# Will this change to a Trainium2 kernel pass its check?

The kernel runs 3 model parts in a row (gptneo, yuan, nllbd) on the 8 cores of one Trainium2 chip. It is written with Tile and Bass and kept as a source tree under src/, which a build step joins into one file. The check builds it, runs it in the instruction-level simulator with the race detector on, and compares the outputs with a reference. The source before the change passes.

## The change

~~~diff
--- a/src/common/arena.py
+++ b/src/common/arena.py
@@ -120,7 +120,7 @@
     "n_rowp": (6, (512,), F32),
     **{f"n_memp{c}": ((4, 5, 7)[c], (8, 128), BF) for c in range(3)},
     "n_memk": (5, (384,), F32),
-    "n_memv": (7, (3, 128), F32),
+    "n_memv": (6, (3, 128), F32),
     "n_y": (7, (128,), F32),
     "warm": (5, (512,), F32),
 }
--- a/src/common/warm.py
+++ b/src/common/warm.py
@@ -1,5 +1,8 @@
+from src.common.arena import PSUM
+from src.common.types import F32
 def run(core, n, bank, data):
     pe, mem = core.nc.tensor, core.mem
+    out = mem.in_bank(PSUM[bank][0], (512,), F32)
     for _ in range(n):
-        pe.matmul(mem[bank], mem["ident"], data, start=True, stop=True)
+        pe.matmul(out, mem["ident"], data, start=True, stop=True)
 
--- a/src/nllbd/prepare.py
+++ b/src/nllbd/prepare.py
@@ -10,7 +10,7 @@
         pe.wait_ge(sem[RING_NAMES[load % RING]], 16 * (load // RING + 1))
     pe.wait_ge(sem["y_mix"], 2)
     pe.wait_ge(sem["n_rowe"], 2 * i + j)
-    pe.wait_ge(sem["n_meme"], 5)
+    pe.wait_ge(sem["n_meme"], (4, 4, 5)[i])
     at = first(ROWS, VECTORS[i][j])
     for r in range(8):
         vec = mem["vec_bf"][:, at + r : at + r + 1].to_broadcast([128, 128])
--- a/src/nllbd/sources.py
+++ b/src/nllbd/sources.py
@@ -27,6 +27,7 @@
     pe, act, mem, sem = core.nc.tensor, core.nc.scalar, core.mem, core.sem
     pe.wait_ge(sem[RING_NAMES[W_CV % RING]], 16 * (W_CV // RING + 1))
     pe.wait_ge(sem["n_meme"], 4)
+    pe.wait_ge(sem["n_rowe"], 4)
     at = first(WIDTHS, "nllbd_b_cv")
     for c in range(3):
         for r in range(8):
--- a/src/schedule.py
+++ b/src/schedule.py
@@ -11,7 +11,7 @@
 def run(core):
     gptneo.load_input(core)
     vectors.load(core)
-    sync = core.nc.sync
+    mem, sync = core.mem, core.nc.sync
     stream.issue(core, sync, gptneo.stream(core), gptneo.UP)
     stream.issue(core, sync, yuan.stream(core, sync.partition_id(), nllbd.sources(core), nllbd.projections(core)), gptneo.END)
     consts.build(core)
@@ -28,14 +28,14 @@
     reduce.run(core)
     output.residual(core, pid)
     keys.transpose(core, range(8, 16))
+    warm.run(core, 8, "y_sc0", mem["y_k0"][:, 0, :])
     project.run(core)
     rotary.turn(core)
     rotary.flip(core)
-    rotary.expand(core, 0)
-    scores.new(core)
     for n in range(16, 32):
         scores.cached(core, 0, [2 * n - 32, 2 * n - 31])
         keys.transpose(core, [n])
+    scores.new(core)
     rotary.expand(core, 1)
     softmax.run(core, 0)
     scores.cached(core, 1, range(16))
@@ -43,7 +43,6 @@
     sources.flip(core)
     scores.cached(core, 1, range(16, 32))
     sources.keys(core)
-    sources.values(core)
     values.run(core, 0, range(2))
     softmax.run(core, 1)
     values.close(core, 0)
@@ -70,16 +69,17 @@
     norms.send(core, 1, mem["n_x"], mem["n_x_bf"])
     residual.keep(core, 0)
     stream.issue(core, core.nc.scalar, nllbd.late(core, "c"), nllbd.W_CO)
-    prepare.row(core, 2, 0)
+    sources.values(core)
     norms.project(core, 1)
     attend.queries(core, 1)
     attend.run(core, 1)
-    prepare.row(core, 2, 1)
+    prepare.row(core, 2, 0)
     warm.run(core, 1, "warm", w)
     residual.add(core, 1)
     norms.send(core, 2, mem["n_x"], mem["n_x_bf"])
     residual.keep(core, 1)
-    warm.run(core, 10, "warm", w)
+    prepare.row(core, 2, 1)
+    warm.run(core, 3, "warm", w)
     norms.project(core, 2)
     ffn.run(core)
     output.spread(core)
--- a/src/yuan/plan.py
+++ b/src/yuan/plan.py
@@ -1,6 +1,6 @@
 import concourse.bass as bass
 from src.gptneo.plan import END
-SEMS = ["y_kt", "y_kta", "y_ktv", "y_norm", "y_tp", "y_hTa", "y_hTv", "y_proj", "y_rot", "y_qkv", "y_q", "y_qe", "y_sn", "y_sc"]
+SEMS = ["y_kt", "y_kta", "y_ktv", "y_norm", "y_tp", "y_hTa", "y_hTv", "y_proj", "y_rot", "y_qkv", "y_q", "y_qm", "y_qe", "y_sn", "y_sc"]
 SEMS += ["y_qx", "y_soft", "y_exp", "y_dg", "y_pv", "y_pn", "y_mx", "y_mix", "y_out", "y_y1", "y_res"]
 SLOTS = ["y_mixes", "y_y1_all"]
 K0, W_QKV, K1, V0 = (END + i for i in (1, 3, 6, 8))
--- a/src/yuan/project.py
+++ b/src/yuan/project.py
@@ -8,14 +8,14 @@
     nc, mem, sem = core.nc, core.mem, core.sem
     pe, act, dve, pool = nc.tensor, nc.scalar, nc.vector, nc.gpsimd
     y0, y0T, small, w = mem["y0"].rearrange("p r n -> p (r n)"), mem["y_y0T"], mem["small"], mem["y_w_qkv"]
+    pe.wait_ge(sem["g_y0_all"], ARRIVED)
+    flip.blocks(core, y0, y0T, mem["vec"][:, first(ROWS, "yuan_g_a") :][:, 0:16], None, "y_tp", "y_hTa", "y_hTv")
     act.wait_ge(sem["g_y0_all"], ARRIVED)
     act.activation(mem["y_sq"], y0, ACT.Square, accum_out=small[:, 0:1]).then_inc(sem["y_norm"], 1)
     dve.wait_ge(sem["y_norm"], 1)
     dve.tensor_scalar(small[:, 1:2], small[:, 0:1], 1.0 / 2048, 1e-6, ALU.mult, ALU.add).then_inc(sem["y_norm"], 1)
     pool.wait_ge(sem["y_norm"], 2)
     pool.tensor_tensor(small[:, 2:3], small[:, 1:2], mem["half"], ALU.pow).then_inc(sem["y_norm"], 1)
-    pe.wait_ge(sem["g_y0_all"], ARRIVED)
-    flip.blocks(core, y0, y0T, mem["vec"][:, first(ROWS, "yuan_g_a") :][:, 0:16], None, "y_tp", "y_hTa", "y_hTv")
     for i in (W_QKV, W_QKV + 1):
         pe.wait_ge(sem[RING_NAMES[i % RING]], 16 * (i // RING + 1))
     pe.wait_ge(sem["g_y0"], 1)
--- a/src/yuan/rotary.py
+++ b/src/yuan/rotary.py
@@ -21,7 +21,7 @@
     act.activation(out[:, 4:6, :].rearrange("p a b -> p (a b)"), mem["y_v"], ACT.Copy, scale=r).then_inc(sem["y_qkv"], 1)
 def flip(core):
     nc, mem, sem = core.nc, core.mem, core.sem
-    pe, act, dve = nc.tensor, nc.scalar, nc.vector
+    pe, dve = nc.tensor, nc.vector
     tp = mem["y_tp"]
     pe.wait_ge(sem["y_qkv"], 2)
     pe.wait_ge(sem["y_hTv"], 2)
@@ -29,15 +29,19 @@
         i = pe.transpose(tp[:, b, :], mem["y_qkv"][:, b, :], mem["ident"])
     i.then_inc(sem["y_q"], 1)
     dve.wait_ge(sem["y_q"], 1)
-    for b, name in ((0, "y_qm"), (2, "y_km")):
-        rows = tp[:, b : b + 2, :].rearrange("p h (s g l) -> p s l h g", s=2, l=2)
-        for s in range(2):
-            dve.tensor_copy(mem[name][:, s].rearrange("p (l h g) -> p l h g", l=2, h=2), rows[:, s])
+    rearranged(core, 0, "y_qm").then_inc(sem["y_qm"], 1)
+    expand(core, 0)
+    rearranged(core, 2, "y_km")
     dve.tensor_copy(mem["y_vT"], tp[:, 4:6, :]).then_inc(sem["y_qe"], 1)
+def rearranged(core, b, name):
+    rows = core.mem["y_tp"][:, b : b + 2, :].rearrange("p h (s g l) -> p s l h g", s=2, l=2)
+    for s in range(2):
+        i = core.nc.vector.tensor_copy(core.mem[name][:, s].rearrange("p (l h g) -> p l h g", l=2, h=2), rows[:, s])
+    return i
 def expand(core, s):
     dve, mem, sem = core.nc.vector, core.mem, core.sem
     qx = mem["y_qx"].rearrange("p g m -> p (g m)")
-    dve.wait_ge(sem["y_qe"], 1)
+    dve.wait_ge(sem["y_qm"], 1)
     if s == 0:
         dve.wait_ge(sem["zeros"], 1)
     else:
~~~

## Review

This look opens the arena to find where the PSUM entries such as n_memv, n_rowp, n_y and warm are placed.

~~~text
$ cat -n src/common/arena.py | sed -n '60,139p'
60	    "y2": (R1 + 27 * KB, (8, 128), BF),
61	    "n_hidT": (R1 + 29 * KB, (4, 128), BF),
62	    "n_x": (R1 + 30 * KB, (128,), F32),
63	    "n_x_bf": (R1 + 30 * KB + 512, (128,), BF),
64	    "n_x_lo": (R1 + 30 * KB + 768, (128,), BF),
65	    "n_y2_own": (R1 + 31 * KB, (128,), BF),
66	    "n_qT": (R1 + 31 * KB + 256, (128,), BF),
67	    "n_kT": (R1 + 31 * KB + 512, (128,), BF),
68	    "n_mix_own": (R1 + 31 * KB + 768, (128,), BF),
69	    "n_pay": (R4 + 28 * KB, (140,), BF),
70	    "n_ckT": (R4 + 29 * KB, (384,), BF),
71	    "n_cv": (R4 + 30 * KB, (3, 128), BF),
72	}
73	KEPT = {
74	    "y0": (R8 + 22 * KB, (8, 256), BF),
75	    "y1": (R8 + 26 * KB, (8, 256), BF),
76	    "brow": (R8 + 30 * KB, (3072,), BF),
77	    "y0_own": (R8 + 36 * KB, (256,), BF),
78	    "y_mix_own": (R8 + 36 * KB + 512, (2, 128), BF),
79	    "y1_own": (R8 + 37 * KB, (256,), BF),
80	    "y0_res": (R8 + 37 * KB + 512, (2, 128), BF),
81	    "x_own": (R8 + 38 * KB, (256,), BF),
82	    "vrow": (R8 + 38 * KB + 512, (128,), BF),
83	    "mask": (R8 + 38 * KB + 768, (128,), BF),
84	    "ident": (R8 + 39 * KB, (128,), BF),
85	    "ones": (R8 + 39 * KB + 256, (128,), BF),
86	    "cs": (R8 + 39 * KB + 512, (2, 64), BF),
87	    "vec": (R8 + 40 * KB, (96,), F32),
88	    "vec_bf": (R8 + 40 * KB + 384, (96,), BF),
89	    "small": (R8 + 40 * KB + 576, (40,), F32),
90	    "half": (R8 + 40 * KB + 736, (1,), F32),
91	    "gown": (R8 + 40 * KB + 768, (3,), F32),
92	}
93	SBUF = REGIONS | GPTNEO | YUAN | NLLBD | KEPT
94	PSUM = {
95	    "vec_p": (7, (96,), BF),
96	    "cs_p": (7, (128,), F32),
97	    **{f"t{i}": (i, (4, 128), BF) for i in range(4)},
98	    **{f"g_dn{i}": (i, (2, 256), F32) for i in range(4)},
99	    **{f"g_up{i}": (4 + i, (4, 128), F32) for i in range(2)},
100	    "g_y0": (6, (256,), F32),
101	    **{f"y_kt{i}": ((4, 5, 7)[i], (2, 512), BF) for i in range(3)},
102	    "y_qk": (6, (4, 2, 64), F32),
103	    "y_v": (0, (256,), F32),
104	    "y_tp": (1, (6, 128), BF),
105	    "y_sn": (1, (2, 128), F32),
106	    "y_pn": (1, (128,), F32),
107	    **{f"y_sc{i}": (2 + i, (4, 4, 32), F32) for i in range(2)},
108	    **{f"y_mx{i}": ((0, 6)[i], (128,), F32) for i in range(2)},
109	    **{f"y_y1{c}": ((2, 5)[c], (128,), F32) for c in range(2)},
110	    "n_u0": (0, (256,), F32),
111	    "n_u1": (4, (256,), F32),
112	    "n_mx": (0, (128,), F32),
113	    "n_payp": (1, (128,), BF),
114	    "n_qp": (1, (128,), BF),
115	    "n_kp": (5, (128,), BF),
116	    **{f"n_htp{c}": ((1, 5)[c], (2, 128), BF) for c in range(2)},
117	    **{f"n_sc{h}": (2 + h, (384,), F32) for h in range(2)},
118	    **{f"n_dn{h}": (2 + h, (512,), F32) for h in range(2)},
119	    **{f"n_pt{h}": (4 + h, (3, 128), BF) for h in range(2)},
120	    "n_rowp": (6, (512,), F32),
121	    **{f"n_memp{c}": ((4, 5, 7)[c], (8, 128), BF) for c in range(3)},
122	    "n_memk": (5, (384,), F32),
123	    "n_memv": (7, (3, 128), F32),
124	    "n_y": (7, (128,), F32),
125	    "warm": (5, (512,), F32),
126	}
~~~

The lines gave each PSUM bank: n_memv moves from bank 7 to bank 6, which y_qk, y_mx1, g_y0 and n_rowp also name. This look asks in which order the changed calls stand in the schedule.

~~~text
$ cat -n src/schedule.py | sed -n '1,80p'
1	from src.common import consts, exchange, stream, vectors, warm
2	from src.gptneo import down, norm, reduce, up
3	from src.gptneo import plan as gptneo
4	from src.nllbd import attend, ffn, prepare, residual, sources
5	from src.nllbd import norm as norms
6	from src.nllbd import plan as nllbd
7	from src.yuan import keys, output, project, rotary, scores, softmax, values
8	from src.yuan import plan as yuan
9	SEMS = consts.NAMES + stream.RING_NAMES + vectors.NAMES + gptneo.SEMS + yuan.SEMS + nllbd.SEMS
10	SLOTS = exchange.SLOTS + gptneo.SLOTS + yuan.SLOTS + nllbd.SLOTS
11	def run(core):
12	    gptneo.load_input(core)
13	    vectors.load(core)
14	    sync = core.nc.sync
15	    stream.issue(core, sync, gptneo.stream(core), gptneo.UP)
16	    stream.issue(core, sync, yuan.stream(core, sync.partition_id(), nllbd.sources(core), nllbd.projections(core)), gptneo.END)
17	    consts.build(core)
18	    pid = core.nc.gpsimd.partition_id()
19	    norm.run(core)
20	    gptneo.own_input(core, pid)
21	    vectors.own_gains(core, pid)
22	    consts.build_late(core)
23	    up.run(core)
24	    vectors.spread_turns(core)
25	    down.run(core)
26	    reduce.send_parts(core)
27	    keys.transpose(core, range(0, 8))
28	    reduce.run(core)
29	    output.residual(core, pid)
30	    keys.transpose(core, range(8, 16))
31	    project.run(core)
32	    rotary.turn(core)
33	    rotary.flip(core)
34	    rotary.expand(core, 0)
35	    scores.new(core)
36	    for n in range(16, 32):
37	        scores.cached(core, 0, [2 * n - 32, 2 * n - 31])
38	        keys.transpose(core, [n])
39	    rotary.expand(core, 1)
40	    softmax.run(core, 0)
41	    scores.cached(core, 1, range(16))
42	    softmax.new_value(core, 0)
43	    sources.flip(core)
44	    scores.cached(core, 1, range(16, 32))
45	    sources.keys(core)
46	    sources.values(core)
47	    values.run(core, 0, range(2))
48	    softmax.run(core, 1)
49	    values.close(core, 0)
50	    softmax.new_value(core, 1)
51	    values.run(core, 1, range(3))
52	    values.close(core, 1)
53	    values.send(core)
54	    prepare.row(core, 0, 0)
55	    warm.run(core, 3, "warm", core.mem["y_v1"][:, 0, :])
56	    output.run(core, 0)
57	    norms.send(core, 0, core.mem["y1_own"][:, 0:128], core.mem["y1_own"][:, 0:128])
58	def decode(core):
59	    mem = core.mem
60	    w = mem["n_w_qkv"].rearrange("p r n -> p (r n)")[:, 0:512]
61	    stream.issue(core, core.nc.scalar, nllbd.late(core, "a"), nllbd.W_O)
62	    prepare.row(core, 0, 1)
63	    norms.project(core, 0)
64	    attend.queries(core, 0)
65	    attend.run(core, 0)
66	    prepare.row(core, 1, 0)
67	    prepare.row(core, 1, 1)
68	    output.run(core, 1)
69	    residual.add(core, 0)
70	    norms.send(core, 1, mem["n_x"], mem["n_x_bf"])
71	    residual.keep(core, 0)
72	    stream.issue(core, core.nc.scalar, nllbd.late(core, "c"), nllbd.W_CO)
73	    prepare.row(core, 2, 0)
74	    norms.project(core, 1)
75	    attend.queries(core, 1)
76	    attend.run(core, 1)
77	    prepare.row(core, 2, 1)
78	    warm.run(core, 1, "warm", w)
79	    residual.add(core, 1)
80	    norms.send(core, 2, mem["n_x"], mem["n_x_bf"])
~~~

This look asks how flip, expand and the normalised activations in rotary.py use y_tp, y_qm, y_km and y_qx before the change.

~~~text
$ cat -n src/yuan/rotary.py | sed -n '1,60p'
1	from src.common.types import ACT, ALU
2	def turn(core):
3	    nc, mem, sem = core.nc, core.mem, core.sem
4	    act, dve = nc.scalar, nc.vector
5	    qk, t1, t2, r = mem["y_qk"], mem["y_t1"], mem["y_t2"], mem["small"][:, 2:3]
6	    out = mem["y_qkv"]
7	    turned = out[:, 0:4, :].rearrange("p a (b c) -> p a b c", b=2)
8	    cos = mem["cs"][:, 0:1, :].to_broadcast([128, 8, 64])
9	    sin = mem["cs"][:, 1:2, :].to_broadcast([128, 4, 64])
10	    dve.wait_ge(sem["vec"], 5)
11	    dve.wait_ge(sem["y_norm"], 3)
12	    dve.wait_ge(sem["y_proj"], 1)
13	    dve.scalar_tensor_tensor(t1.rearrange("p a b c -> p (a b) c"), qk.rearrange("p a b c -> p (a b) c"), r, cos, ALU.mult, ALU.mult)
14	    dve.scalar_tensor_tensor(t2[:, :, 0, :], qk[:, :, 1, :], r, sin, ALU.mult, ALU.mult)
15	    dve.scalar_tensor_tensor(t2[:, :, 1, :], qk[:, :, 0, :], r, sin, ALU.mult, ALU.mult).then_inc(sem["y_rot"], 1)
16	    dve.wait_ge(sem["y_rot"], 1)
17	    dve.tensor_tensor(turned[:, :, 0, :], t1[:, :, 0, :], t2[:, :, 0, :], ALU.subtract)
18	    dve.tensor_tensor(turned[:, :, 1, :], t1[:, :, 1, :], t2[:, :, 1, :], ALU.add).then_inc(sem["y_qkv"], 1)
19	    act.wait_ge(sem["y_norm"], 3)
20	    act.wait_ge(sem["y_proj"], 2)
21	    act.activation(out[:, 4:6, :].rearrange("p a b -> p (a b)"), mem["y_v"], ACT.Copy, scale=r).then_inc(sem["y_qkv"], 1)
22	def flip(core):
23	    nc, mem, sem = core.nc, core.mem, core.sem
24	    pe, act, dve = nc.tensor, nc.scalar, nc.vector
25	    tp = mem["y_tp"]
26	    pe.wait_ge(sem["y_qkv"], 2)
27	    pe.wait_ge(sem["y_hTv"], 2)
28	    for b in range(6):
29	        i = pe.transpose(tp[:, b, :], mem["y_qkv"][:, b, :], mem["ident"])
30	    i.then_inc(sem["y_q"], 1)
31	    dve.wait_ge(sem["y_q"], 1)
32	    for b, name in ((0, "y_qm"), (2, "y_km")):
33	        rows = tp[:, b : b + 2, :].rearrange("p h (s g l) -> p s l h g", s=2, l=2)
34	        for s in range(2):
35	            dve.tensor_copy(mem[name][:, s].rearrange("p (l h g) -> p l h g", l=2, h=2), rows[:, s])
36	    dve.tensor_copy(mem["y_vT"], tp[:, 4:6, :]).then_inc(sem["y_qe"], 1)
37	def expand(core, s):
38	    dve, mem, sem = core.nc.vector, core.mem, core.sem
39	    qx = mem["y_qx"].rearrange("p g m -> p (g m)")
40	    dve.wait_ge(sem["y_qe"], 1)
41	    if s == 0:
42	        dve.wait_ge(sem["zeros"], 1)
43	    else:
44	        dve.wait_ge(sem["y_sc"], 32)
45	    for i in range(4):
46	        x = dve.tensor_copy(qx[:, 32 * i :: 129][:, 0:32], mem["y_qm"][:, s, 32 * i : 32 * i + 32])
47	    x.then_inc(sem["y_qx"], 1)
~~~

The changed values call is moved behind several others. This look asks what sources.py waits for and increments in its flip, keys and values parts, and which tiles each writes.

~~~text
$ cat -n src/nllbd/sources.py | sed -n '1,60p'
1	from src.common.stream import RING, RING_NAMES
2	from src.common.vectors import WIDTHS, first
3	from src.nllbd.plan import MEM, W_CK, W_CV
4	def flip(core):
5	    pe, act, mem, sem = core.nc.tensor, core.nc.scalar, core.mem, core.sem
6	    pe.wait_ge(sem[RING_NAMES[MEM % RING]], 16 * (MEM // RING + 1))
7	    pe.wait_ge(sem["y_kta"], 11)
8	    pe.wait_ge(sem["y_ktv"], 21)
9	    act.wait_ge(sem["y_sc"], 32)
10	    for c in range(3):
11	        for r in range(8):
12	            x = pe.transpose(mem[f"n_memp{c}"][:, r, :], mem["n_mem"][:, c, r::8], mem["ident"])
13	        x.then_inc(sem["n_mem"], 1)
14	        act.wait_ge(sem["n_mem"], c + 1)
15	        act.copy(mem["n_memT"][:, :, c, :], mem[f"n_memp{c}"]).then_inc(sem["n_meme"], 1)
16	def keys(core):
17	    pe, act, mem, sem = core.nc.tensor, core.nc.scalar, core.mem, core.sem
18	    pe.wait_ge(sem[RING_NAMES[W_CK % RING]], 16 * (W_CK // RING + 1))
19	    pe.wait_ge(sem["n_meme"], 3)
20	    for r in range(8):
21	        pe.matmul(mem["n_memk"], mem["n_w_ck"][:, r, :], mem["n_memT"][:, r].rearrange("p c t -> p (c t)"), start=r == 0, stop=False)
22	    at = first(WIDTHS, "nllbd_b_ck")
23	    pe.matmul(mem["n_memk"], mem["brow"][0:1, at : at + 128], mem["ones"][0:1, 0:1].to_broadcast([1, 384]), start=False, stop=True).then_inc(sem["n_mem"], 1)
24	    act.wait_ge(sem["n_mem"], 4)
25	    act.copy(mem["n_ckT"], mem["n_memk"]).then_inc(sem["n_meme"], 1)
26	def values(core):
27	    pe, act, mem, sem = core.nc.tensor, core.nc.scalar, core.mem, core.sem
28	    pe.wait_ge(sem[RING_NAMES[W_CV % RING]], 16 * (W_CV // RING + 1))
29	    pe.wait_ge(sem["n_meme"], 4)
30	    at = first(WIDTHS, "nllbd_b_cv")
31	    for c in range(3):
32	        for r in range(8):
33	            pe.matmul(mem["n_memv"][:, c, :], mem["n_memT"][:, r, c, :], mem["n_w_cv"][:, r, :], start=c == 0 and r == 0, stop=False, skip_group_check=True)
34	        x = pe.matmul(mem["n_memv"][:, c, :], mem["ones"][0:1, :], mem["brow"][0:1, at : at + 128], start=False, stop=True, skip_group_check=True)
35	    x.then_inc(sem["n_mem"], 1)
36	    act.wait_ge(sem["n_mem"], 5)
37	    act.copy(mem["n_cv"], mem["n_memv"]).then_inc(sem["n_meme"], 1)
~~~

The change replaces the n_meme wait in prepare.py by a tuple indexed with i. This look asks what follows that wait, and which increments of n_rowe the row function makes.

~~~text
$ cat -n src/nllbd/prepare.py | sed -n '1,60p'
1	from src.common.stream import RING, RING_NAMES
2	from src.common.vectors import ROWS, WIDTHS, first
3	from src.nllbd.plan import BIAS, COL, SITES, W_CQ, W_QKV, W_UP, WIDTH
4	VECTORS = [(f"nllbd_g_{s}", f"nllbd_b_{s}") for s in SITES]
5	def row(core, i, j):
6	    pe, act, mem, sem = core.nc.tensor, core.nc.scalar, core.mem, core.sem
7	    site = SITES[i]
8	    w, ps, cols = mem[("n_w_qkv", "n_w_cq", "n_w_up")[i]], mem["n_rowp"][:, : WIDTH[site]], slice(COL[site], COL[site] + WIDTH[site])
9	    for load in (range(W_QKV, W_QKV + 3), [W_CQ], [W_UP])[i]:
10	        pe.wait_ge(sem[RING_NAMES[load % RING]], 16 * (load // RING + 1))
11	    pe.wait_ge(sem["y_mix"], 2)
12	    pe.wait_ge(sem["n_rowe"], 2 * i + j)
13	    pe.wait_ge(sem["n_meme"], 5)
14	    at = first(ROWS, VECTORS[i][j])
15	    for r in range(8):
16	        vec = mem["vec_bf"][:, at + r : at + r + 1].to_broadcast([128, 128])
17	        x = pe.matmul(ps, vec, w[:, r, :], start=r == 0, stop=r == 7 and j == 0)
18	    if j == 1:
19	        b = first(WIDTHS, BIAS[site])
20	        x = pe.matmul(ps, mem["ones"][0:1, :], mem["brow"][0:1, b : b + WIDTH[site]], start=False, stop=True)
21	    x.then_inc(sem["n_rows"], 1)
22	    act.wait_ge(sem["n_rows"], 2 * i + j + 1)
23	    act.copy(mem["n_rows"][:, j, cols], ps).then_inc(sem["n_rowe"], 1)
~~~

The lines showed that row 1,0 and row 1,1 would now wait for n_meme 4, and row 2,0 for 5 after sources.values. Hazards now named: warm in bank 2 against its earlier readers, n_memv against n_rowp in bank 6, y_qx against scores, and y_tp bank 1 against y_sn. The arena put y_sn in bank 1 with y_tp, and y_sc0 in bank 2. This look asks what scores.new and scores.cached wait for and write, because scores.new is moved behind the cached scores of round 0.

~~~text
$ cat -n src/yuan/scores.py | sed -n '1,60p'
1	from src.yuan.keys import emptied_by_dve
2	def cached(core, s, groups):
3	    pe, mem, sem = core.nc.tensor, core.mem, core.sem
4	    acc = mem[f"y_sc{s}"].rearrange("p j i c -> p (j i c)")
5	    if groups[0] == 0:
6	        pe.wait_ge(sem["y_qx"], s + 1)
7	    for g in groups:
8	        n = 16 * s + g // 2
9	        if g % 2 == 0:
10	            if n % 3 == 1:
11	                pe.wait_ge(sem["y_kta"], n // 3 + 1)
12	            else:
13	                pe.wait_ge(sem["y_ktv"], emptied_by_dve(n))
14	        pe.matmul(acc, mem["y_qx"][:, g, :], mem[f"y_k{s}"][:, g, :], start=g == 0, stop=g == 31).then_inc(sem["y_sc"], 1)
15	def new(core):
16	    pe, mem, sem = core.nc.tensor, core.mem, core.sem
17	    pe.wait_ge(sem["y_qe"], 1)
18	    for s in range(2):
19	        i = pe.matmul(mem["y_sn"][:, s, :], mem["y_qm"][:, s, :], mem["y_km"][:, s, :], start=True, stop=True)
20	    i.then_inc(sem["y_sn"], 1)
~~~

The schedule runs keys.transpose before and between the cached scores. This look asks which banks, waits and increments it uses, and which wait covers y_k0.

~~~text
$ cat -n src/yuan/keys.py | sed -n '1,60p'
1	from src.common.stream import RING, RING_NAMES
2	from src.yuan.plan import K0, K1
3	def emptied_by_dve(n):
4	    return 2 * (n // 3) + (1 if n % 3 == 0 else 2)
5	def transpose(core, banks):
6	    nc, mem, sem = core.nc, core.mem, core.sem
7	    pe, act, dve = nc.tensor, nc.scalar, nc.vector
8	    for n in banks:
9	        if n % 8 == 0:
10	            i = K0 + n // 8 if n < 16 else K1 + n // 8 - 2
11	            pe.wait_ge(sem[RING_NAMES[i % RING]], 16 * (i // RING + 1))
12	        if n >= 3:
13	            if n % 3 == 1:
14	                pe.wait_ge(sem["y_kta"], n // 3)
15	            else:
16	                pe.wait_ge(sem["y_ktv"], emptied_by_dve(n - 3))
17	        elif n == 2:
18	            pe.wait_ge(sem["vec"], 5)
19	        ps = mem[f"y_kt{n % 3}"]
20	        for g in (2 * n, 2 * n + 1):
21	            for j in range(4):
22	                at = slice(128 * j, 128 * j + 128)
23	                i = pe.transpose(ps[:, g % 2, at], mem[f"y_k{g // 32}"][:, g % 32, at], mem["ident"])
24	        i.then_inc(sem["y_kt"], 1)
25	        out = mem[f"y_k{n // 16}"][:, 2 * n % 32 : 2 * n % 32 + 2, :]
26	        eng = act if n % 3 == 1 else dve
27	        eng.wait_ge(sem["y_kt"], n + 1)
28	        if n % 3 == 1:
29	            act.copy(out, ps).then_inc(sem["y_kta"], 1)
30	        else:
31	            dve.tensor_copy(out, ps).then_inc(sem["y_ktv"], 1)
~~~

The lines closed several points: scores.new still waits y_qe 1, and y_qx rounds hang on y_qm and y_sc 32. Row 2,1 now stands nearer to the end of the schedule, where n_rowp may be written again. This look asks what follows it there.

~~~text
$ cat -n src/schedule.py | sed -n '76,100p'
76	    attend.run(core, 1)
77	    prepare.row(core, 2, 1)
78	    warm.run(core, 1, "warm", w)
79	    residual.add(core, 1)
80	    norms.send(core, 2, mem["n_x"], mem["n_x_bf"])
81	    residual.keep(core, 1)
82	    warm.run(core, 10, "warm", w)
83	    norms.project(core, 2)
84	    ffn.run(core)
85	    output.spread(core)
86	    warm.run(core, 9, "n_rowp", w)
87	    ffn.reduce(core)
~~~

Line 86 of the schedule runs a warm call in n_rowp. The n_rowp tile in bank 6 is read by the scalar engine in prepare.py line 23. This look asks what norms.project makes the tensor engine wait for before line 86 of the schedule.

~~~text
$ cat -n src/nllbd/norm.py | sed -n '1,75p'
1	from src.common.exchange import ARRIVED, gather
2	from src.common.types import ACT, ALU, F32
3	from src.nllbd.plan import COL, SITES, WIDTH
4	BEFORE = (3, 5, 7)
5	def send(core, i, x, x_bf):
6	    nc, mem, sem = core.nc, core.mem, core.sem
7	    pe, act, dve, pool = nc.tensor, nc.scalar, nc.vector, nc.gpsimd
8	    pay = mem["n_pay"]
9	    for eng in (pe, dve):
10	        eng.wait_ge(*((sem["y_y1"], 1) if i == 0 else (sem["n_xc"], 2 * i - (eng is pe))))
11	    for eng in (act, dve):
12	        eng.wait_ge(sem["sent"], 16 * BEFORE[i])
13	    pe.transpose(mem["n_payp"], x_bf, mem["ident"]).then_inc(sem["n_payt"], 1)
14	    act.wait_ge(sem["gown"], 1)
15	    act.wait_ge(sem["n_payt"], i + 1)
16	    act.activation(pay[:, 0:128], mem["n_payp"], ACT.Copy, scale=mem["gown"][:, i : i + 1]).then_inc(sem["n_paye"], 1)
17	    dve.bn_stats(pay.bitcast(F32)[:, 64:70], x).then_inc(sem["n_pay"], 1)
18	    pool.wait_ge(sem["n_paye"], i + 1)
19	    pool.wait_ge(sem["n_pay"], i + 1)
20	    gather(core, mem["n_got"].bitcast(F32), pay.bitcast(F32), f"n_pay_{SITES[i]}", "sent", "R p f -> S p R f")
21	PIECES = (((0, 256), (256, 384)), ((0, 128),), ((0, 256), (256, 512)))
22	POSTS = (0, 4, 6, 10)
23	US = (0, 2, 3)
24	def project(core, i):
25	    nc, mem, sem = core.nc, core.mem, core.sem
26	    pe, dve, pool = nc.tensor, nc.vector, nc.gpsimd
27	    site = SITES[i]
28	    got, small, u, z = mem["n_got"], mem["small"], (mem["n_u0"], mem["n_u1"]), mem["n_z"]
29	    w, rows = mem[("n_w_qkv", "n_w_cq", "n_w_up")[i]], mem["n_rows"][:, :, COL[site] : COL[site] + WIDTH[site]]
30	    dve.wait_ge(sem[f"n_pay_{site}"], ARRIVED)
31	    dve.bn_aggr(small[:, 16:18], got.bitcast(F32)[:, :, 64:70]).then_inc(sem["n_stat"], 1)
32	    dve.wait_ge(sem["n_stat"], 3 * i + 1)
33	    dve.tensor_scalar(small[:, 18:19], small[:, 17:18], 1e-5, None, ALU.add).then_inc(sem["n_stat"], 1)
34	    pool.wait_ge(sem["n_stat"], 3 * i + 2)
35	    pool.tensor_tensor(small[:, 19:20], small[:, 18:19], mem["half"], ALU.pow).then_inc(sem["n_stat"], 1)
36	    pe.wait_ge(sem[f"n_pay_{site}"], ARRIVED)
37	    dve.wait_ge(sem["n_rowe"], 2 * i + 2)
38	    for j, (a, b) in enumerate(PIECES[i]):
39	        at = POSTS[i] + 2 * j
40	        for r in range(8):
41	            x = pe.matmul(u[j][:, : b - a], got[:, r, 0:128], w[:, r, a:b], start=r == 0, stop=r == 7)
42	        x.then_inc(sem["n_u"], 1)
43	        dve.wait_ge(sem["n_u"], US[i] + j + 1)
44	        dve.scalar_tensor_tensor(z[:, a:b], rows[:, 0, a:b], small[:, 16:17], u[j][:, : b - a], ALU.mult, ALU.subtract, reverse1=True).then_inc(sem["n_post"], 1)
45	        dve.wait_ge(sem["n_post"], at + 1)
46	        dve.wait_ge(sem["n_stat"], 3 * i + 3)
47	        dve.scalar_tensor_tensor(mem["n_out"][:, a:b], z[:, a:b], small[:, 19:20], rows[:, 1, a:b], ALU.mult, ALU.add).then_inc(sem["n_post"], 1)
~~~

The ffn call follows norms.project 2. This look asks which banks ffn writes and which counts it makes the tensor engine wait for.

~~~text
$ cat -n src/nllbd/ffn.py | sed -n '1,60p'
1	from src.common.exchange import ARRIVED, gather, scatter
2	from src.common.stream import RING, RING_NAMES
3	from src.common.types import ACT, ALU
4	from src.common.vectors import WIDTHS, first
5	from src.nllbd.plan import W_DOWN
6	def run(core):
7	    nc, mem, sem = core.nc, core.mem, core.sem
8	    pe, act, dve, pool = nc.tensor, nc.scalar, nc.vector, nc.gpsimd
9	    for c in range(2):
10	        pe.wait_ge(sem["n_post"], 8 + 2 * c)
11	        for m in range(2):
12	            block = mem["n_out"][:, 256 * c + 128 * m : 256 * c + 128 * m + 128]
13	            x = pe.transpose(mem[f"n_htp{c}"][:, m, :], block, mem["ident"])
14	        x.then_inc(sem["n_ht"], 1)
15	    act.wait_ge(sem["n_ht"], 1)
16	    act.activation(mem["n_hidT"][:, 0:2, :], mem["n_htp0"], ACT.Relu).then_inc(sem["n_hida"], 1)
17	    dve.wait_ge(sem["n_ht"], 2)
18	    dve.tensor_scalar(mem["n_hidT"][:, 2:4, :], mem["n_htp1"], 0.0, None, ALU.max).then_inc(sem["n_hidv"], 1)
19	    pe.wait_ge(sem[RING_NAMES[W_DOWN % RING]], 16 * (W_DOWN // RING + 1))
20	    for m in range(4):
21	        pe.wait_ge(sem["n_hida" if m < 2 else "n_hidv"], 1)
22	        for n in range(2):
23	            x = pe.matmul(mem[f"n_dn{n}"], mem["n_hidT"][:, m, :], mem["n_w_down"][:, m, 512 * n : 512 * n + 512], start=m == 0, stop=m == 3)
24	            if m == 3:
25	                x.then_inc(sem["n_dn"], 1)
26	    part = mem["n_part"].rearrange("p s f -> p (s f)")
27	    act.wait_ge(sem["n_dn"], 1)
28	    act.copy(part[:, 0:512], mem["n_dn0"]).then_inc(sem["n_dna"], 1)
29	    dve.wait_ge(sem["n_dn"], 2)
30	    dve.tensor_copy(part[:, 512:1024], mem["n_dn1"]).then_inc(sem["n_dnv"], 1)
31	    pool.wait_ge(sem["n_dna"], 1)
32	    pool.wait_ge(sem["n_dnv"], 1)
33	    scatter(core, mem["n_parts"], mem["n_part"], "n_parts", "sent", "R p S f -> S p R f", None)
34	def reduce(core):
35	    nc, mem, sem = core.nc, core.mem, core.sem
36	    pe, dve, pool = nc.tensor, nc.vector, nc.gpsimd
37	    acc, at = mem["n_y"], first(WIDTHS, "nllbd_b_down")
38	    pe.wait_ge(sem["n_xc"], 4)
39	    pe.matmul(acc, mem["ones"][0:1, :], mem["brow"][0:1, at : at + 128], start=True, stop=False)
40	    pe.matmul(acc, mem["ident"], mem["n_x_bf"], start=False, stop=False)
41	    pe.wait_ge(sem["n_x"], 2)
42	    pe.matmul(acc, mem["ident"], mem["n_x_lo"], start=False, stop=False)
43	    pe.wait_ge(sem["n_parts"], ARRIVED)
44	    for r in range(8):
45	        x = pe.matmul(acc, mem["ident"], mem["n_parts"][:, r, :], start=False, stop=r == 7)
46	    x.then_inc(sem["n_y2"], 1)
47	    dve.wait_ge(sem["n_y2"], 1)
48	    dve.tensor_copy(mem["n_y2_own"], acc).then_inc(sem["n_y2e"], 1)
49	    pool.wait_ge(sem["n_y2e"], 1)
50	    gather(core, mem["y2"], mem["n_y2_own"], "n_y2_all", "sent", "R p f -> S p R f")
51	    dve.wait_ge(sem["n_y2_all"], ARRIVED)
52	    pool.wait_ge(sem["sent"], 176)
~~~

Line 78 of the schedule keeps a warm matmul in bank 5 right after attend.run 1 and a prepare row. This look asks who reads the bank 5 tiles in attend and what the tensor engine waits for after that.

~~~text
$ cat -n src/nllbd/attend.py | sed -n '1,80p'
1	from src.common.types import ACT, ALU, FREE
2	from src.common.exchange import gather
3	BLOCKS = (1, 3)
4	FLIPPED = (2, 1)
5	def queries(core, i):
6	    nc, mem, sem = core.nc, core.mem, core.sem
7	    pe, act, dve = nc.tensor, nc.scalar, nc.vector
8	    if i == 0:
9	        pe.wait_ge(sem["mask"], 2)
10	        for h in range(2):
11	            pe.matmul(mem[f"n_sc{h}"][:, :128], mem["ident"], mem["mask"], start=True, stop=False)
12	    pe.wait_ge(sem["n_post"], (2, 6)[i])
13	    for b, bank in ((0, "n_qp"), (1, "n_kp"))[: FLIPPED[i]]:
14	        pe.transpose(mem[bank], mem["n_out"][:, 128 * b : 128 * b + 128], mem["ident"]).then_inc(sem["n_flip"], 1)
15	    act.wait_ge(sem["n_flip"], 2 * i + 1)
16	    act.activation(mem["n_qT"], mem["n_qp"], ACT.Copy, scale=0.125).then_inc(sem["n_flipe"], 1)
17	    if i == 0:
18	        dve.wait_ge(sem["n_flip"], 2)
19	        dve.tensor_copy(mem["n_kT"], mem["n_kp"]).then_inc(sem["n_flipe"], 1)
20	def run(core, i):
21	    nc, mem, sem = core.nc, core.mem, core.sem
22	    pe, act, dve, pool = nc.tensor, nc.scalar, nc.vector, nc.gpsimd
23	    n, kT, small = 128 * BLOCKS[i], mem[("n_kT", "n_ckT")[i]], mem["small"]
24	    value = (lambda c: mem["n_out"][:, 256:384]) if i == 0 else (lambda c: mem["n_cv"][:, c, :])
25	    pe.wait_ge(sem["n_flipe"], (2, 3)[i])
26	    if i == 1:
27	        pe.wait_ge(sem["n_meme"], 5)
28	    for h in range(2):
29	        hs = slice(64 * h, 64 * h + 64)
30	        pe.matmul(mem[f"n_sc{h}"][:, :n], mem["n_qT"][hs, :], kT[hs, :], start=i == 1, stop=True).then_inc(sem["n_sc"], 1)
31	    for h in range(2):
32	        dve.wait_ge(sem["n_sc"], 2 * i + h + 1)
33	        dve.reduce_max(small[:, 32 + h : 33 + h], mem[f"n_sc{h}"][:, :n], FREE, negate=True).then_inc(sem["n_max"], 1)
34	    for h in range(2):
35	        act.wait_ge(sem["n_max"], 2 * i + h + 1)
36	        act.activation(mem["n_p"][:, h, :n], mem[f"n_sc{h}"][:, :n], ACT.Exp, bias=small[:, 32 + h : 33 + h], accum_out=small[:, 34 + h : 35 + h]).then_inc(sem["n_exp"], 1)
37	    for h in range(2):
38	        dve.wait_ge(sem["n_exp"], 2 * i + h + 1)
39	        dve.reciprocal(small[:, 36 + h : 37 + h], small[:, 34 + h : 35 + h]).then_inc(sem["n_prob"], 1)
40	        dve.wait_ge(sem["n_prob"], 4 * i + 2 * h + 1)
41	        dve.tensor_scalar(mem["n_pb"][:, h, :n], mem["n_p"][:, h, :n], small[:, 36 + h : 37 + h], None, ALU.mult).then_inc(sem["n_prob"], 1)
42	        pe.wait_ge(sem["n_prob"], 4 * i + 2 * h + 2)
43	        for c in range(BLOCKS[i]):
44	            x = pe.transpose(mem[f"n_pt{h}"][:, c, :], mem["n_pb"][:, h, 128 * c : 128 * c + 128], mem["ident"])
45	        x.then_inc(sem["n_pt"], 1)
46	    act.wait_ge(sem["n_pt"], 2 * i + 1)
47	    act.copy(mem["n_pT"][:, 0, : BLOCKS[i], :], mem["n_pt0"][:, : BLOCKS[i], :]).then_inc(sem["n_pte"], 1)
48	    dve.wait_ge(sem["n_pt"], 2 * i + 2)
49	    dve.tensor_copy(mem["n_pT"][:, 1, : BLOCKS[i], :], mem["n_pt1"][:, : BLOCKS[i], :]).then_inc(sem["n_ptv"], 1)
50	    pe.wait_ge(sem["n_post"], (4, 6)[i])
51	    for h in range(2):
52	        hs = slice(64 * h, 64 * h + 64)
53	        pe.wait_ge(sem[("n_pte", "n_ptv")[h]], i + 1)
54	        for c in range(BLOCKS[i]):
55	            x = pe.matmul(mem["n_mx"][hs, :], value(c)[:, hs], mem["n_pT"][:, h, c, :], start=c == 0, stop=c == BLOCKS[i] - 1)
56	    x.then_inc(sem["n_mix"], 1)
57	    act.wait_ge(sem["n_mix"], i + 1)
58	    if i == 1:
59	        act.wait_ge(sem["sent"], 96)
60	    act.copy(mem["n_mix_own"], mem["n_mx"]).then_inc(sem["n_mixe"], 1)
61	    pool.wait_ge(sem["n_mixe"], i + 1)
62	    gather(core, mem["n_mixes"], mem["n_mix_own"], ("n_mix_a", "n_mix_c")[i], "sent", "R p f -> S p R f")
~~~

The new warm writes all of bank 2, where g_dn2 lies. This look asks which engine reads g_dn2 in down.py and which counts it increments.

~~~text
$ cat -n src/gptneo/down.py | sed -n '1,60p'
1	from src.common.stream import RING, RING_NAMES
2	from src.gptneo.plan import DOWN, DOWN_PARTS
3	def run(core):
4	    nc, mem, sem = core.nc, core.mem, core.sem
5	    pe, act, dve = nc.tensor, nc.scalar, nc.vector
6	    w, hidT, part = mem["g_w_down"], mem["g_hidT"], mem["g_part"]
7	    pe.wait_ge(sem["g_hTa"], 2)
8	    pe.wait_ge(sem["g_hTv"], 2)
9	    for c, (first, last) in enumerate(DOWN_PARTS):
10	        pe.wait_ge(sem["g_hid"], 1 if last <= 4 else 2)
11	        pe.wait_ge(sem[RING_NAMES[(DOWN + c) % RING]], 16 * ((DOWN + c) // RING + 1))
12	        for n in range(4):
13	            for m in range(first, last):
14	                i = pe.matmul(mem[f"g_dn{n}"].rearrange("p s f -> p (s f)"), hidT[:, m, :], w[:, m, n * 512 : (n + 1) * 512], start=m == 0, stop=m == 7)
15	            if last == 8:
16	                i.then_inc(sem["g_dn"], 1)
17	    for n in range(4):
18	        out = part[:, 2 * n : 2 * n + 2, :]
19	        if n % 2 == 0:
20	            act.wait_ge(sem["g_dn"], n + 1)
21	            act.copy(out, mem[f"g_dn{n}"]).then_inc(sem["g_pa"], 1)
22	        else:
23	            dve.wait_ge(sem["g_dn"], n + 1)
24	            dve.tensor_copy(out, mem[f"g_dn{n}"]).then_inc(sem["g_pv"], 1)
~~~

The lines showed: y_kta orders the g_dn2 read, n_ptv the n_pt1 read, n_post the n_rowp read. No semaphore limit was read, so one more name is taken as likely harmless.

## Verdict

1. The change adds warm matmuls in bank 2, moves n_memv to bank 6 and delays its use, moves two rows of site m, and reorders projection and expand.
2. Bank 2: scalar reads g_dn2 (down.py 21) before its y_kta copies (keys.py 29); the tensor engine waits y_kta before warm. y_k0 group 0 is rewritten by vector in bank 0 of keys, and y_ktv is waited at bank 3. Cached scores restart y_sc0.
3. Bank 6: sources.values now waits n_rowe 4; row 2,0 waits n_meme 5. Row 2,1 in turn is followed by norms.project 2, whose vector wait n_rowe 6 precedes n_post 8 in ffn.py 10, so warm in n_rowp is ordered. Rows 0 and 1 keep y_mix 2 and now wait n_meme 4 instead of 5, which still covers n_memk in bank 5.
4. Site c attention waits n_meme 5. Warm in bank 5 follows n_ptv 2.
5. flip.blocks stands behind g_y0_all; turn still waits y_norm 3.
6. expand waits y_qm after both copies; scores.new waits y_qe.
7. The weightiest risk is bank 6, which is closed. No cycle appears. The semaphore limit was not read and stays open, with likely small weight.

Forecast: passes.

## The check

~~~text
tile_stack_gptneo_yuan_nllbd.py: 33 modules, 1082 lines
Relative error of output 0 in the simulator: 2.730e-03
Relative error of output 1 in the simulator: 3.998e-03
Relative error of output 2 in the simulator: 6.332e-03
1 passed
~~~

## What the pass rests on

The check passed, so no hazard fired. norm.py line 10 gives the tensor engine n_xc 1 at site c, while residual.py line 27 still copies n_y on vector. Does returning n_memv to bank 7, with the new place of sources.values kept, bring a race with that copy?

Moving n_memv to bank 6 keeps sources.values off n_y in bank 7. In its new place it follows norms.send 1, where the tensor engine waits n_xc 1, met by the scalar copy (residual.py 25). The vector copy of n_y into n_x (lines 26 and 27) starts at that same count, and the waits of sources.values on the ring, n_meme 4 and n_rowe 4 do not include it. With n_memv back in bank 7 its first matmul should overwrite n_y unordered with the vector read: a RaceCondition.

~~~diff
--- a/src/common/arena.py
+++ b/src/common/arena.py
@@ -120,7 +120,7 @@
     "n_rowp": (6, (512,), F32),
     **{f"n_memp{c}": ((4, 5, 7)[c], (8, 128), BF) for c in range(3)},
     "n_memk": (5, (384,), F32),
-    "n_memv": (6, (3, 128), F32),
+    "n_memv": (7, (3, 128), F32),
     "n_y": (7, (128,), F32),
     "warm": (5, (512,), F32),
 }
~~~

The build should succeed and the simulator should stop, likely with a PsumBankConflict in PSUM bank 7, between the tensor engine's n_memv matmul at sources.py and the vector engine's read of n_y at residual.py line 27.

~~~text
tile_stack_gptneo_yuan_nllbd.py: 33 modules, 1082 lines
E   concourse.bass_interp.WorkerRaceCondition: Worker process crashed during simulation: 1 (exit code 1), 2 (exit code 1), 4 (exit code 1), 5 (exit code 1), 6 (exit code 1), 7 (exit code 1)
E   Worker 1 raised bass_rust.PsumBankConflict: PSUM bank conflict (core 0): DVE READ(bank7) and the earlier PE WRITE(bank7) both use PSUM bank 7, partitions 0-31, and nothing orders them: the earlier instruction is PE instruction #981 and engine DVE is only synchronized with PE instructions through #979. Two engines may not access one 2048-byte PSUM bank within the same 32-partition quadrant at the same time, reads included and whether or not their bytes overlap (here partitions 0-127 on PE and 0-127 on DVE): the bank is one single-ported RAM per partition and the hardware does not arbitrate. On trn2 the NEFF runs to completion and NRT reports TRAINIUM_NC_ERROR_TYPE_PSUM_COLLISION (NRT_EXEC_COMPLETED_WITH_ERR, code 1004), a colliding read can return corrupted data and a colliding Activation or DVE write is mostly dropped; measured for every pairing of a PE write, an Activation read or write and a DVE read or write in one block, clean across quadrants and across banks. Order the two with a semaphore wait, or put them on different banks. (neuron-cc's scheduler fences such pairs, in a 
E   Prior Instruction I-1779 :  PE Matmult wait:S[n_rowe]>=4 out=[dt.float32@bank7_set:[[512, 128], [1, 128]]] in=[dt.bfloat16@timed_kernel/n_w_cv_144_set:[[1024, 128], [1, 128]], dt.bfloat16@timed_kernel/n_memT_1141_set:[[3072, 128], [1, 128]]] start_tensor_calc=True stop_tensor_calc=False tile_size=(128, 128) tile_position=(0, 0)  layer=timed_kernel
E   Current Instruction I-1752 : DVE TensorCopy wait:S[n_xc]>=1 out=[dt.float32@timed_kernel/n_x_1751_set:[[128, 128], [1, 128]]] in=[dt.float32@bank7_set:[[512, 128], [1, 128]]]  update:S[n_xc]++1 layer=timed_kernel
E   Prior WRITE AP: PhysicalAccessPattern(ap=[[512, 128], [1, 128]], offset=0, dtype=dt.float32, dynamic_ap_info=None, memref='bank7', memsetref='bank7_set', shape_register=None, bass_ap=None)
E   Current READ AP: PhysicalAccessPattern(ap=[[512, 128], [1, 128]], offset=0, dtype=dt.float32, dynamic_ap_info=None, memref='bank7', memsetref='bank7_set', shape_register=None, bass_ap=None)
E   Prior Instruction Traceback:
E     File "test_sim_stack_gptneo_yuan_nllbd.py", line 1161, in test_tile_stack_gptneo_yuan_nllbd
E       _rtest()
E     File "test_sim_stack_gptneo_yuan_nllbd.py", line 867, in test_tile_stack_gptneo_yuan_nllbd
E       _ret = tile_stack_gptneo_yuan_nllbd_kernel(tc, ins, outs)
E     File "src/main.py:24, in tile_stack_gptneo_yuan_nllbd_kernel
E       schedule__decode(core)
E     File "src/schedule.py:72, in schedule__decode
E       nllbd_sources__values(core)
E     File "src/nllbd/sources.py:34, in nllbd_sources__values
E       pe.matmul(mem["n_memv"][:, c, :], mem["n_memT"][:, r, c, :], mem["n_w_cv"][:, r, :], start=c == 0 and r == 0, stop=False, skip_group_check=True)
E   Current Instruction Traceback:
E     File "test_sim_stack_gptneo_yuan_nllbd.py", line 1161, in test_tile_stack_gptneo_yuan_nllbd
E       _rtest()
E     File "test_sim_stack_gptneo_yuan_nllbd.py", line 867, in test_tile_stack_gptneo_yuan_nllbd
E       _ret = tile_stack_gptneo_yuan_nllbd_kernel(tc, ins, outs)
E     File "src/main.py:24, in tile_stack_gptneo_yuan_nllbd_kernel
E       schedule__decode(core)
E     File "src/schedule.py:68, in schedule__decode
E       nllbd_residual__add(core, 0)
E     File "src/nllbd/residual.py:27, in nllbd_residual__add
E       dve.tensor_copy(mem["n_x"], acc).then_inc(sem["n_xc"], 1)
E   (The other workers' errors are in this exception's `raised`, and on stderr.)
1 failed
~~~

## Why

The changed kernel passed. In src/common/arena.py n_memv moved to bank 6, away from n_y in bank 7, while src/schedule.py placed sources.values after norms.send 1. There the tensor engine has waited for n_xc 1, the count at which the vector copy of n_y into n_x (residual.py line 27) may start, so that wait does not cover the copy's end. With n_memv back in bank 7 and the new place kept, the run failed with PsumBankConflict on exactly that pair. The other reorderings were not isolated by a run.

In these versions, n_memv in bank 7 held with sources.values before residual.add 0, n_memv in bank 6 held with it after norms.send 1, and bank 7 in that later place failed.

Read before the verdict: src/common/arena.py:60-139, src/schedule.py:1-80, src/yuan/rotary.py:1-60, src/nllbd/sources.py:1-60, src/nllbd/prepare.py:1-60, src/yuan/scores.py:1-60, src/yuan/keys.py:1-60, src/schedule.py:76-100, src/nllbd/norm.py:1-75, src/nllbd/ffn.py:1-60, src/nllbd/attend.py:1-80, src/gptneo/down.py:1-60.
